# Will this change to a Trainium2 kernel pass its check?

The kernel runs 4 model parts in a row (lintf, samvit, mingru, tinystar) on the 8 cores of one Trainium2 chip. It is written with Tile and Bass and kept as a source tree under src/, which a build step joins into one file. The check builds it, runs it in the instruction-level simulator with the race detector on, and compares the outputs with a reference. The source before the change passes.

## The change

~~~diff
--- a/src/common/norm.py
+++ b/src/common/norm.py
@@ -2,7 +2,8 @@
 def statistics(p, x, chunks, stat, mean, root, eps, ready):
     dve, rows = p.dve, x.shape[0]
     for i, c in enumerate(chunks):
-        m = dve.after(ready).bn_stats(stat[:rows, i, :], x[:, c])
+        part = x[(slice(None), *c)] if isinstance(c, tuple) else x[:, c]
+        m = dve.after(ready).bn_stats(stat[:rows, i, :], part)
     m = dve.after(m).bn_aggr(mean[:rows, :], stat[:rows, : len(chunks), :])
     m = dve.after(m).tensor_scalar(root[:rows, :], mean[:rows, 1:2], eps, None, ALU.add)
     return p.pool.after(m).tensor_tensor(root[:rows, :], root[:rows, :], p.t("half")[:rows, :], ALU.pow)
--- a/src/samvit/attend.py
+++ b/src/samvit/attend.py
@@ -19,11 +19,11 @@
         chain(p, p.bank[b].ap[:, 0:384], [(t("flip"), t("s.hank")[:, par::2, :])], part="first")
 def norm(p, side):
     t, cols = p.t, p.t("s.cols")
-    x = t("s.x").rearrange("p a f -> p (a f)")
-    m = p.dve.tensor_copy(t("s.x"), t("l.pair")[:, bass.ds(side, 1), :])
-    spin(p, 4, 2, m)
-    root = statistics(p, x, C.CHUNKS, t("stat"), t("mean"), t("root")[:, 0:1], C.EPS, m)
-    xn = centred(p, t("s.xn")[:, 0:512], x, t("mean"), t("root")[:, 0:1], root)
+    x = t("l.pair")[:, bass.ds(side, 1), :]
+    root = statistics(p, x, [(slice(None), c) for c in C.CHUNKS], t("stat"), t("mean"), t("root")[:, 0:1], C.EPS, None)
+    xn = centred(p, t("s.xn")[:, 0:512].rearrange("p (a f) -> p a f", a=1), x, t("mean"), t("root")[:, 0:1], root)
+    p.dve.tensor_copy(t("s.x"), x)
+    spin(p, 4, 3)
     turned = turn(p, t("s.xn")[:, 0:512], (1, 0), (REPEATED[4:6], REPEATED[0:4]), xn)[::-1]
     marks = []
     for lane, bank, tiles in ((p.dve, 0, range(0, 4)), (p.act, 1, range(4, 6))):
--- a/src/schedule.py
+++ b/src/schedule.py
@@ -76,7 +76,7 @@
             p.stream.through("m.up", after=pieces.here)
             ready = ahead(p)
             t_keys.turn(p, range(0, 12), (4, 5, 6, 7), t_keys.double(p))
-            warm.spin(p, 1, 7)
+            warm.spin(p, 1, 4)
             g = m_scan.stage(p, pieces, ready)
             trail = exchange.scatter(p, "trail", t("m.gT"), t("m.g"), g)
             p.stream.through("m.down", after=trail.here)
~~~

## Review

The change moves the copy of l.pair into s.x behind the statistics in src/samvit/attend.py and alters two spin counts. What does the whole of attend.py show about s.x, l.pair, spin and the order of norm's calls?

~~~text
$ cat -n src/samvit/attend.py | sed -n '1,80p'
1	from concourse import bass
2	from src.common.isa import ALU, FN
3	from src.common.mm import bias_row, chain, cols_by, rows_by
4	from src.common.norm import centred, statistics
5	from src.common.turn import bf16, scaled, turn
6	from src.common.vectors import JOINED, REPEATED, SIX, columns
7	from src.common.warm import spin
8	from src.samvit import config as C
9	EVEN, ODD = 5, 6
10	Q_BANKS, K_BANKS = (2, 3, 7), (0, 1, 2)
11	def ahead(p):
12	    parts = [(p.t("s.wide"), JOINED), (p.t("s.wide"), SIX), (p.t("s.tall"), [slice(0, 128)])]
13	    columns(p, p.t("s.cols"), parts, 1, p.stream.mark("s.vec"), p.act)
14	def prepare(p):
15	    t = p.t
16	    p.act.engine.preload_act_table(FN.Exp)
17	    p.dve.tensor_scalar(t("s.half")[:2, :], t("s.rows")[:2, :], 0.5, None, ALU.mult)
18	    for par, b in enumerate((EVEN, ODD)):
19	        chain(p, p.bank[b].ap[:, 0:384], [(t("flip"), t("s.hank")[:, par::2, :])], part="first")
20	def norm(p, side):
21	    t, cols = p.t, p.t("s.cols")
22	    x = t("s.x").rearrange("p a f -> p (a f)")
23	    m = p.dve.tensor_copy(t("s.x"), t("l.pair")[:, bass.ds(side, 1), :])
24	    spin(p, 4, 2, m)
25	    root = statistics(p, x, C.CHUNKS, t("stat"), t("mean"), t("root")[:, 0:1], C.EPS, m)
26	    xn = centred(p, t("s.xn")[:, 0:512], x, t("mean"), t("root")[:, 0:1], root)
27	    turned = turn(p, t("s.xn")[:, 0:512], (1, 0), (REPEATED[4:6], REPEATED[0:4]), xn)[::-1]
28	    marks = []
29	    for lane, bank, tiles in ((p.dve, 0, range(0, 4)), (p.act, 1, range(4, 6))):
30	        for n, i in enumerate(tiles):
31	            m = scaled(p, lane, t("s.hT")[:, i, :], bf16(p.bank[bank])[:, n * 128 : n * 128 + 128],
32	                       C.column(cols, C.TILES_A, i, C.GAIN_A), C.column(cols, C.TILES_A, i, C.BIAS_A), turned[bank])
33	        p.bank[bank].free = m
34	        marks.append(m)
35	    return marks
36	def project(p, hT):
37	    t, cols = p.t, p.t("s.cols")
38	    vb = p.bank[4]
39	    for j in range(3):
40	        s = slice(j * 128, j * 128 + 128)
41	        qb, kb = p.bank[Q_BANKS[j]], p.bank[K_BANKS[j]]
42	        q = chain(p, qb.ap[:, 0:128], cols_by(t("s.hT"), t("s.wq"), s), [hT, qb.free])
43	        q = p.dve.after(q).tensor_scalar(t("s.qT")[:, j, :], qb.ap[:, 0:128], cols[:, C.BIAS_Q + j : C.BIAS_Q + j + 1], C.SCALE, ALU.add, ALU.mult)
44	        k = chain(p, kb.ap[:, 0:128], cols_by(t("s.hT"), t("s.wk"), s), kb.free)
45	        k = p.act.after(k).activation(t("s.kT")[:, j, :], kb.ap[:, 0:128], FN.Identity, bias=cols[:, C.BIAS_K + j : C.BIAS_K + j + 1])
46	        qb.free, kb.free = q, k
47	    v = chain(p, vb.ap[:, 0:384], rows_by(t("s.hT"), t("s.wv"), slice(0, 384)) + [bias_row(p, t("s.rows"), C.ROW_V, slice(0, 384), 128)])
48	    v = p.dve.after(v).tensor_copy(t("s.v"), vb.ap[:, 0:384].rearrange("p (h f) -> p h f", h=6))
49	    vb.free = v
50	    p.stream.through("s.up2", after=hT[0])
51	    return [q, k], v
52	def stage(p, side):
53	    return project(p, norm(p, side))
~~~

attend.py shows s.x filled by p.dve from l.pair at the run-time index side, and spin ordered behind that copy by m. What do statistics and centred in norm.py run on, and do their slices accept a three-dimensional x?

~~~text
$ cat -n src/common/norm.py | sed -n '1,60p'
1	from src.common.isa import ALU, FN
2	def statistics(p, x, chunks, stat, mean, root, eps, ready):
3	    dve, rows = p.dve, x.shape[0]
4	    for i, c in enumerate(chunks):
5	        m = dve.after(ready).bn_stats(stat[:rows, i, :], x[:, c])
6	    m = dve.after(m).bn_aggr(mean[:rows, :], stat[:rows, : len(chunks), :])
7	    m = dve.after(m).tensor_scalar(root[:rows, :], mean[:rows, 1:2], eps, None, ALU.add)
8	    return p.pool.after(m).tensor_tensor(root[:rows, :], root[:rows, :], p.t("half")[:rows, :], ALU.pow)
9	def centred(p, out, x, mean, root, mark):
10	    rows = x.shape[0]
11	    return p.dve.after(mark).tensor_scalar(out, x, mean[:rows, 0:1], root[:rows, :], ALU.subtract, ALU.mult)
12	def centred_halves(p, out, pair, mean, root, shift, mark):
13	    rows = out.shape[0]
14	    low = p.dve.after(mark).tensor_scalar(out[:, 0:512], pair[:, 0, :], mean[:rows, 0:1], root[:rows, :], ALU.subtract, ALU.mult)
15	    m = p.act.after(mark).activation(shift[:rows, :], mean[:rows, 0:1], FN.Identity, scale=root[:rows, :])
16	    m = p.act.after(m).activation(shift[:rows, :], shift[:rows, :], FN.Identity, scale=-1.0)
17	    high = p.act.after(m).activation(out[:, 512:768], pair[:, 1, 0:256], FN.Identity, bias=shift[:rows, :], scale=root[:rows, :])
18	    return [low, high]
19	def mean_square(p, x, junk, total, root, eps, ready):
20	    rows, n = x.shape[0], x.shape[1]
21	    m = p.act.after(ready).activation(junk, x, FN.Square, accum_out=total[:rows, :])
22	    m = p.dve.after(m).tensor_scalar(root[:rows, :], total[:rows, :], 1.0 / n, eps, ALU.mult, ALU.add)
23	    return p.pool.after(m).tensor_tensor(root[:rows, :], root[:rows, :], p.t("half")[:rows, :], ALU.pow)
~~~

Here the open point is the spin routine: what do its arguments mean, which bank does it write, and what does it do without a mark?

~~~text
$ cat -n src/common/warm.py | sed -n '1,60p'
1	def spin(p, bank, count, after=None):
2	    ident = p.t("ident")
3	    wide = ident.rearrange("p (a n) -> p a n", a=1).to_broadcast([128, 4, 128])
4	    out = p.bank[bank].ap.rearrange("p (a n) -> p a n", a=4)
5	    for i in range(count):
6	        lane = p.pe.after(after, p.bank[bank].free)
7	        m = (lane if i == count - 1 else lane.quiet).matmul(out, ident, wide, start=True, stop=True)
8	    return m
~~~

statistics runs on DVE at norm.py lines 5 to 7 and on Pool at line 8, centred on DVE at line 11, and warm.py lines 6 and 7 make only the last spin matmul non-quiet, waiting on after and bank.free. What does schedule.py show around norm's caller, side, l.pair and spin(p, 1, 7)?

~~~text
$ cat -n src/schedule.py | sed -n '1,80p'
1	from contextlib import ExitStack
2	from src.common import consts, exchange, outputs, slots, warm
3	from src.common.isa import ALU, FN
4	from src.common.program import Program
5	from src.lintf import attend as l_attend
6	from src.lintf import loads as l_loads
7	from src.lintf import mix as l_mix
8	from src.lintf import mlp as l_mlp
9	from src.lintf import plan as l_plan
10	from src.mingru import loads as m_loads
11	from src.mingru import mlp as m_mlp
12	from src.mingru import plan as m_plan
13	from src.mingru import scan as m_scan
14	from src.mingru import windows as m_windows
15	from src.samvit import attend as s_attend
16	from src.samvit import loads as s_loads
17	from src.samvit import mlp as s_mlp
18	from src.samvit import plan as s_plan
19	from src.samvit import scores as s_scores
20	from src.tinystar import attend as t_attend
21	from src.tinystar import keys as t_keys
22	from src.tinystar import loads as t_loads
23	from src.tinystar import mlp as t_mlp
24	from src.tinystar import plan as t_plan
25	from src.tinystar import query as t_query
26	from src.tinystar import total as t_total
27	PLAN = [*consts.PLAN, *slots.PLAN, *l_plan.PLAN, *s_plan.PLAN, *m_plan.PLAN, *t_plan.PLAN]
28	def fill(p, core):
29	    first, second = s_loads.batches(p, core)
30	    m_own, m_late = m_loads.batches(p)
31	    vec, kn, vn, t_first, t_late = t_loads.batches(p, core)
32	    for batches in (first, second, m_own[1:], [kn], m_own[:1], [vec], m_late, t_first, [vn], t_late):
33	        p.stream.add(batches)
34	def ahead(p):
35	    ready = m_scan.ahead(p)
36	    t_query.ahead(p)
37	    p.dve.tensor_scalar(p.t("t.eighth"), p.t("t.rows")[0:2, :], 0.125, None, ALU.mult)
38	    return ready
39	def run(tc, ins, outs):
40	    with ExitStack() as stack, tc.manual_schedule():
41	        p = Program(tc, ins, outs, PLAN, stack)
42	        t, nc = p.t, p.nc
43	        p.stream.add(l_loads.batches(p))
44	        side = nc.vector.snap(nc.vector.partition_id() // 4)
45	        p.gathered = slots.gathered(p)
46	        with p.section("lintf"):
47	            p.stream.through("l.rows2")
48	            core = nc.sync.partition_id()
49	            fill(p, core)
50	            consts.make(p)
51	            nc.gpsimd.remote_dma_hostgen_rebase()
52	            k, mine = l_attend.stage(p)
53	            states = exchange.gather(p, "states", t("l.states"), t("l.mine").rearrange("p j f -> p (j f)"), mine)
54	            p.stream.through("s.rows", after=states.here)
55	            y = l_mlp.stage(p, l_mix.stage(p, k, states))
56	            warm.spin(p, 0, 10)
57	            rows = exchange.swap(p, "rows", t("l.pair")[:, 0, :], t("l.pair")[:, 1, :], y)
58	            p.stream.through("s.far", after=rows.here)
59	        with p.section("samvit"):
60	            s_attend.ahead(p)
61	            s_attend.prepare(p)
62	            qk, v = s_attend.stage(p, side)
63	            m_windows.prepare(p)
64	            mT = s_scores.stage(p, qk, v)
65	            heads = exchange.swap(p, "heads", t("s.other"), t("s.mT").rearrange("p j r -> p (j r)"), mT)
66	            p.stream.through("s.down1", after=heads.here)
67	            s_mlp.early(p, mT)
68	            part = s_mlp.stage(p, heads)
69	            exchange.to_first(p, "y0", [(p.gathered["y0"], t("l.pair")[:, 1, :])], None)
70	            halves = exchange.scatter(p, "halves", t("s.halves"), t("s.part"), part, "R (m S j) c -> S (R m j) c", m=4, j=4)
71	            p.stream.through("m.gate", after=halves.here)
72	        with p.section("mingru"):
73	            p.act.engine.preload_act_table(FN.Silu)
74	            piece = m_windows.stage(p, None)
75	            pieces = exchange.gather(p, "pieces", t("m.pieces"), t("m.piece").rearrange("p k r -> p (k r)"), piece)
76	            p.stream.through("m.up", after=pieces.here)
77	            ready = ahead(p)
78	            t_keys.turn(p, range(0, 12), (4, 5, 6, 7), t_keys.double(p))
79	            warm.spin(p, 1, 7)
80	            g = m_scan.stage(p, pieces, ready)
~~~

schedule.py line 44 snaps side on nc.vector, line 57 passes both halves of l.pair to a swap, and line 69 sends l.pair again. How does exchange.py make engines wait for swapped rows, and who writes them?

~~~text
$ cat -n src/common/exchange.py | sed -n '1,80p'
1	from concourse.libnrt import CoreAddress, get_dma_mask_from_physical, logical_to_physical_core_id
2	from concourse.replica_groups import get_cc_xor_peer_info
3	from src.common.isa import GROUP
4	from src.common.lanes import Mark
5	CORES_PER_NODE = 128
6	TO_FIRST = 4 * 16 + 4 * 8
7	class Sent:
8	    def __init__(self, here, there):
9	        self.here, self.there = here, there
10	def _semaphores(p, name):
11	    return [p.tc.alloc_semaphore(f"{name}_{end}", fresh=True) for end in ("in", "out")]
12	def _track(p, arrived, n, dst, sent, m, src):
13	    p.foreign += [(arrived, n, dst), (sent, m, src)]
14	    return Sent(Mark(sent, m), Mark(arrived, n))
15	def flat(marks):
16	    if isinstance(marks, (list, tuple)):
17	        return [m for part in marks for m in flat(part)]
18	    return [] if marks is None else [marks]
19	def _broadcast(p, name, dst, src, ready, **how):
20	    arrived, sent = _semaphores(p, name)
21	    pool, last = p.nc.gpsimd, flat(ready)
22	    p.pool.after(last[:-1])
23	    if not p.entered:
24	        how["bir_kernel_barrier"], p.entered = GROUP, True
25	    trigger = pool.remote_dma_broadcast_einops(dst, src, remote_sem=arrived, local_sem=sent, **how)
26	    if last:
27	        trigger.wait_op(last[-1].sem, last[-1].count, "sem-ge")
28	    return _track(p, arrived, trigger.ins.remote_sem_inc(), dst, sent, pool.remote_dma_broadcast_local_sem_inc, src)
29	def gather(p, name, every, mine, ready):
30	    return _broadcast(p, name, every, mine, ready, repeat="R p f -> S p R f")
31	def scatter(p, name, out, mine, ready, pattern="R p S f -> S p R f", **sizes):
32	    return _broadcast(p, name, out, mine, ready, rearrange=pattern, sizes=sizes or None)
33	def swap(p, name, theirs, mine, ready):
34	    arrived, sent = _semaphores(p, name)
35	    pool = p.nc.gpsimd
36	    for arm in pool.switch_core_id(n=CORES_PER_NODE):
37	        peer = get_cc_xor_peer_info(arm.logical, 4)
38	        pool.wait_ge(ready.sem, ready.count)
39	        pool.remote_dma(theirs, mine, remote_sem=arrived, local_sem=sent, pid=peer.peer_pid, routing_id=peer.peer_routing_id, dma_engine_mask=peer.peer_dma_mask)
40	    n = bin(peer.peer_dma_mask).count("1")
41	    return _track(p, arrived, n, theirs, sent, n, mine)
42	def to_first(p, name, pieces, ready):
43	    arrived, sent = _semaphores(p, name)
44	    pool = p.nc.gpsimd
45	    for arm in pool.switch_core_id(n=CORES_PER_NODE):
46	        rank = arm.logical % 8
47	        here, there = (logical_to_physical_core_id(k) for k in (arm.logical, arm.logical - rank))
48	        first, mask = CoreAddress.from_physical(there), get_dma_mask_from_physical(here, there)
49	        for m in flat(ready):
50	            pool.wait_ge(m.sem, m.count)
51	        for gathered, mine in pieces:
52	            pool.remote_dma(gathered[:, rank, :], mine, remote_sem=arrived, local_sem=sent, pid=first.pnc, routing_id=first.rid, dma_engine_mask=mask)
53	        own = len(pieces) * bin(mask).count("1")
54	        if rank:
55	            pool.nop().then_inc(arrived, len(pieces) * TO_FIRST)
56	        if own < len(pieces) * 16:
57	            pool.nop().then_inc(sent, len(pieces) * 16 - own)
58	    for gathered, mine in pieces:
59	        p.foreign += [(arrived, len(pieces) * TO_FIRST, gathered), (sent, len(pieces) * 16, mine)]
~~~

exchange.py shows line 13, and line 59 for to_first, adding to p.foreign the semaphores, counts and memory of transfers; swap puts no wait on DVE itself. exchange.py leaves open who consumes p.foreign. What do program.py's section, stream, foreign and bank definitions wait for when a section such as lintf ends?

~~~text
$ cat -n src/common/program.py | sed -n '1,80p'
1	from contextlib import contextmanager
2	from src.common.arena import Arena
3	from src.common.lanes import EPOCH, Lane
4	from src.common.stream import Stream
5	class Bank:
6	    def __init__(self, ap):
7	        self.ap, self.free = ap, None
8	class Program:
9	    def __init__(self, tc, ins, outs, plan, stack):
10	        self.tc, self.nc = tc, tc.nc
11	        nc = tc.nc
12	        self.ins = {k: v[tuple(slice(None) for _ in v.shape)] for k, v in ins.items()}
13	        self.outs = [v[:, :] for v in outs]
14	        engines = dict(pe=nc.tensor, act=nc.scalar, dve=nc.vector, pool=nc.gpsimd)
15	        self.lanes = {k: Lane(k, e, tc.alloc_semaphore("lane_" + k)) for k, e in engines.items()}
16	        self.pe, self.act, self.dve, self.pool = (self.lanes[k] for k in engines)
17	        self.arena = Arena(tc, plan, stack)
18	        self.pairs = self.arena.pairs
19	        self.bank = [Bank(self.pairs[i // 2][:, i % 2, :]) for i in range(8)]
20	        self.stream = Stream(self)
21	        self.entered = False
22	    def t(self, name):
23	        return self.arena.ap(name)
24	    @contextmanager
25	    def section(self, name):
26	        done = {}
27	        EPOCH[0] += 1
28	        with self.tc.tile_critical(name=name, done=done):
29	            for lane in self.lanes.values():
30	                lane.begin()
31	            for bank in self.bank:
32	                bank.free = None
33	            self.stream.begin()
34	            self.finished, self.foreign = {}, []
35	            yield
36	            self.stream.finish(done)
37	            for sem, count, ap in self.foreign:
38	                done.setdefault((sem, count), []).append(whole(ap))
39	            for lane in self.lanes.values():
40	                assert lane.covered, f"{name}: the last instructions of {lane.name} raise nothing"
41	                if lane.count:
42	                    late = [whole(a) for n, a in lane.touched.items() if n not in self.finished]
43	                    done.setdefault((lane.sem, lane.count), []).extend(late)
44	            for tensor, mark in self.finished.values():
45	                done.setdefault((mark.sem, mark.count), []).append(tensor)
46	    def finish(self, ap, mark):
47	        self.finished[ap.tensor.name] = (whole(ap), mark)
48	def whole(ap):
49	    t = ap.tensor
50	    return t[tuple(slice(None) for _ in t.shape)]
~~~

program.py lines 36 to 45 pass transfers to tile_critical's done at a section's end. Hazard one: s.x is now written late. Which lines read, write or place s.x, l.pair and s.xn?

~~~text
$ grep -rnE 's\.x\b|l\.pair|s\.xn' src
src/samvit/mlp.py:13:    t, x = p.t, p.t("s.x").rearrange("p a f -> p (a f)")
src/samvit/mlp.py:29:    xn = centred_halves(p, t("s.xn"), p.pairs[RESIDUAL][:, :, :], t("mean"), t("root")[:, 0:1], t("root")[:, 1:2], root)
src/samvit/mlp.py:30:    turned = turn(p, t("s.xn"), (6, 0), (SIX[4:6], SIX[0:4]), xn)
src/samvit/plan.py:23:        ("s.x", (128, 1, 512), BF16),
src/samvit/plan.py:24:        ("s.xn", (128, 768), BF16),
src/samvit/attend.py:22:    x = t("s.x").rearrange("p a f -> p (a f)")
src/samvit/attend.py:23:    m = p.dve.tensor_copy(t("s.x"), t("l.pair")[:, bass.ds(side, 1), :])
src/samvit/attend.py:26:    xn = centred(p, t("s.xn")[:, 0:512], x, t("mean"), t("root")[:, 0:1], root)
src/samvit/attend.py:27:    turned = turn(p, t("s.xn")[:, 0:512], (1, 0), (REPEATED[4:6], REPEATED[0:4]), xn)[::-1]
src/schedule.py:57:            rows = exchange.swap(p, "rows", t("l.pair")[:, 0, :], t("l.pair")[:, 1, :], y)
src/schedule.py:69:            exchange.to_first(p, "y0", [(p.gathered["y0"], t("l.pair")[:, 1, :])], None)
src/common/slots.py:5:    ("l.pair", (128, 2, 512), BF16),
src/lintf/mlp.py:34:    return p.dve.after(m).tensor_copy(t("l.pair")[:, 1, :], bank.ap)
~~~

Five lines in src name l.pair, and src/samvit/mlp.py is the reader of s.x besides attend.py. On which engine and after which mark does mlp.py read s.x?

~~~text
$ cat -n src/samvit/mlp.py | sed -n '1,60p'
1	from src.common.gelu import up_gelu
2	from src.common.isa import ALU, FN
3	from src.common.mm import bias_row, chain
4	from src.common.norm import centred_halves, statistics
5	from src.common.turn import bf16, scaled, turn
6	from src.common.vectors import SIX
7	from src.common.warm import spin
8	from src.samvit import config as C
9	RESIDUAL, PARTIAL = 1, 2
10	def halves(p, pair):
11	    return [p.pairs[pair][:, 0, :], p.pairs[pair][:, 1, 0:256]]
12	def early(p, mT):
13	    t, x = p.t, p.t("s.x").rearrange("p a f -> p (a f)")
14	    for c, out in enumerate(halves(p, RESIDUAL)):
15	        cols = C.COLS[c]
16	        steps = [(t("ident"), x[:, C.CHUNKS[c]]), bias_row(p, t("s.rows"), C.ROW_O, cols, 128)]
17	        steps += [(t("s.mT")[:, k, :], t("s.own")[:, k, cols], mT) for k in range(3)]
18	        chain(p, out, steps, [p.bank[2].free, p.bank[3].free], part="first")
19	def projected(p, heads):
20	    t = p.t
21	    other = t("s.other").rearrange("p (k r) -> p k r", k=3)
22	    for c, out in enumerate(halves(p, RESIDUAL)):
23	        x1 = chain(p, out, [(other[:, k, :], t("s.far")[:, k, C.COLS[c]]) for k in range(3)], [heads.there, p.stream.mark("s.far")], part="next")
24	    return x1
25	def norm(p, x1):
26	    t, cols = p.t, p.t("s.cols")
27	    row = p.pairs[RESIDUAL][:, :, :].rearrange("p a f -> p (a f)")[:, 0:768]
28	    root = statistics(p, row, C.COLS, t("stat"), t("mean"), t("root")[:, 0:1], C.EPS, x1)
29	    xn = centred_halves(p, t("s.xn"), p.pairs[RESIDUAL][:, :, :], t("mean"), t("root")[:, 0:1], t("root")[:, 1:2], root)
30	    turned = turn(p, t("s.xn"), (6, 0), (SIX[4:6], SIX[0:4]), xn)
31	    marks = []
32	    for lane, bank, m0, tiles in ((p.dve, 0, turned[1], range(0, 4)), (p.act, 6, turned[0], range(4, 6))):
33	        for n, k in enumerate(tiles):
34	            m = scaled(p, lane, t("s.h2T")[:, k, :], bf16(p.bank[bank])[:, n * 128 : n * 128 + 128],
35	                       C.column(cols, C.TILES_M, k, C.GAIN_M), C.column(cols, C.TILES_M, k, C.BIAS_M), m0)
36	        p.bank[bank].free = m
37	        marks.append(m)
38	    xh = p.act.after(xn).activation(t("s.xh"), row, FN.Copy, scale=0.5)
39	    return marks, xh
40	def stage(p, heads):
41	    t = p.t
42	    p.act.engine.preload_act_table(FN.Gelu_apprx_tanh)
43	    x1 = projected(p, heads)
44	    spin(p, 4, 6)
45	    h2, xh = norm(p, x1)
46	    p.stream.through("t.vec", after=h2[0])
47	    hid = up_gelu(p, t("s.hid"), t("s.h2T"), t("s.up"), t("s.cols"), C.BIAS_UP, (0, 1, 6, 7), h2, [p.stream.mark("s.up0", "s.up1", "s.up2")] * 3)
48	    for c, out in enumerate(halves(p, PARTIAL)):
49	        steps = [bias_row(p, t("s.half"), C.ROW_DOWN, C.COLS[c], 128)]
50	        steps += [(t("s.hid")[:, j, :], t("s.down")[:, j, C.COLS[c]], hid[j], p.stream.mark(f"s.down{j // 6}")) for j in range(12)]
51	        m = chain(p, out, steps, p.bank[4 + c].free)
52	        m = p.dve.after(m, xh).tensor_tensor(t("s.part")[:, C.COLS[c]], out, t("s.xh")[:, C.COLS[c]], ALU.add)
53	    return m
~~~

mlp.py line 16 reads s.x by PE in early, after PE waited on later DVE marks through hT in attend.py line 42. Hazard two: does bn_stats accept a three-dimensional input at a run-time index, and where does lib define it?

~~~text
$ grep -rnE 'def bn_stats|def tensor_scalar\b|def bn_aggr|bn_stats.*(shape|max|dim|FMAX)|BN_STATS' lib/concourse
(library or docs, not printed)
~~~

The three-dimensional input stays open. Hazard three is section entry, with first touches such as l.pair by bn_stats. What do docs say of tile_critical and of done at section entry?

~~~text
$ grep -rnE 'tile_critical|done=|manual_schedule' docs
(library or docs, not printed)
~~~

docs 02-tile.md line 149 opens how Tile and the kernel share ordering with done. Are waits at section entry set per engine or per instruction, and does the first reader of l.pair in the section matter?

~~~text
$ cat -n docs/trainium-docs/programming-models/02-tile.md | sed -n '116,170p'
(library or docs, not printed)
~~~

By 02-tile.md line 153, in a section with done Tile has a body instruction wait for the earlier work on whichever tensors that instruction touches, so the first reader of l.pair likely needs no special role. Does chain in mm.py make PE wait for the hT marks?

~~~text
$ cat -n src/common/mm.py | sed -n '1,45p'
1	def chain(p, out, steps, ready=None, part=None):
2	    for i, (a, b, *marks) in enumerate(steps):
3	        last = i == len(steps) - 1
4	        lane = p.pe.after(ready, marks)
5	        m = (lane if last else lane.quiet).matmul(out, a, b, start=part != "next" and i == 0, stop=last, skip_group_check=part is not None)
6	    return m
7	def rows_by(xT, w, cols):
8	    return [(xT[:, k, :], w[:, k, cols]) for k in range(xT.shape[1])]
9	def cols_by(xT, w, cols):
10	    return [(w[:, k, cols], xT[:, k, :]) for k in range(xT.shape[1])]
11	def bias_row(p, stack, i, cols, rows):
12	    n = i + 1
13	    return (p.t("ident")[:n, i : i + 1].to_broadcast([n, rows]), stack[:n, cols])
14	def bias_col(p, stack, i, cols, rows):
15	    n = i + 1
16	    return (stack[:n, cols], p.t("ident")[:n, i : i + 1].to_broadcast([n, rows]))
~~~

mm.py line 4 answers yes: chain waits on ready, so attend.py line 42 puts PE behind the hT marks. The three-dimensional input to bn_stats remains unsettled by any line read. Does the check accept the changed kernel?

## Verdict

1. The change makes bn_stats and centred read l.pair directly at side, copies s.x after centred, drops the spin's mark, and alters two spin counts.
2. Arrival of l.pair: 02-tile.md line 153 has Tile make a body instruction wait for earlier work on its tensors; exchange.py line 13 and program.py lines 37 and 38 list the swap. The first reader becomes bn_stats, still on DVE, whose register holds side (schedule.py line 44).
3. s.x: mlp.py line 16 reads it on PE. The copy precedes the DVE scaled instructions, whose marks reach PE through attend.py line 42 and mm.py line 4. This read stays ordered. 02-tile.md line 154 covers aliases of s.x from the earlier section.
4. Bank 4 and PE: warm.py lines 6 and 7 have an unmarked spin wait on bank.free alone; the section entry clears it (program.py lines 31 and 32), and Tile orders the earlier users. The shorter spin on bank 1 gives no mark that schedule.py line 79 keeps.
5. Weighing most and still open: bn_stats on [128, 1, n] after slicing a run-time slice. dve_rust.pyi describes [P, n]; no line read refuses the singleton dimension, and the element order is the same. It likely works.

Forecast: passes.

## The check

~~~text
tile_stack_lintf_samvit_mingru_tinystar.py: 46 modules, 1577 lines
Relative error of output 0 in the simulator: 2.730e-03
Relative error of output 1 in the simulator: 4.127e-03
Relative error of output 2 in the simulator: 5.168e-03
Relative error of output 3 in the simulator: 6.173e-03
1 passed
~~~

## What the pass rests on

The check passed, so bn_stats takes the three-dimensional run-time slice. The copy's safety now rests on its place ahead of DVE marks that PE awaits. Which waits on DVE does src/samvit/scores.py give PE before early?

~~~text
$ cat -n src/samvit/scores.py | sed -n '1,60p'
1	from src.common.isa import ALU, FN, X
2	from src.common.turn import bf16
3	from src.common.warm import spin
4	from src.samvit.attend import EVEN, ODD
5	MIX = 7
6	def scores(p, par, qk):
7	    t, lo, bank = p.t, par * 64, p.bank[(EVEN, ODD)[par]]
8	    for j in range(3):
9	        lane = p.pe.after(qk)
10	        m = (lane if j == 2 else lane.quiet).matmul(bank.ap[:, j * 128 : j * 128 + 128], t("s.qT")[lo : lo + 64, j, :], t("s.kT")[lo : lo + 64, j, :], start=False, stop=True, skip_group_check=True)
11	    return m
12	def softmax(p, par, m):
13	    t, bank = p.t, p.bank[(EVEN, ODD)[par]]
14	    s = bank.ap[:, 0:384].rearrange("p (j r) -> p j r", j=3)
15	    top, total, pr = t("s.top")[:, par, :], t("s.sum")[:, par, :], t("s.pr")[:, par, :, :]
16	    m = p.dve.after(m).tensor_reduce(top, s, X, ALU.max, negate=True)
17	    for j in range(3):
18	        m = p.act.after(m).activation(pr[:, j, :], s[:, j, :], FN.Exp, bias=top[:, j : j + 1], accum_out=total[:, j : j + 1])
19	    bank.free = m
20	    return m
21	def normalise(p, par, m):
22	    t = p.t
23	    total, pr = t("s.sum")[:, par, :], t("s.pr")[:, par, :, :]
24	    m = p.dve.after(m).reciprocal(total, total)
25	    marks = [p.dve.after(m).tensor_scalar(pr[:, j, :], pr[:, j, :], total[:, j : j + 1], None, ALU.mult) for j in range(3)]
26	    return marks
27	def mixed(p, par, marks, v):
28	    t, lo, bank = p.t, par * 64, p.bank[par]
29	    dst = bf16(bank)[:, 0:384].rearrange("p (j r) -> p j r", j=3)
30	    for j in range(3):
31	        lane = p.pe.after(marks[j], bank.free)
32	        m = (lane if j == 2 else lane.quiet).transpose(dst[:, j, :], t("s.pr")[:, par, j, :], t("ident"))
33	    if par == 0:
34	        m = p.dve.after(m).tensor_copy(t("s.prT")[:, par, :, :], dst)
35	    else:
36	        m = p.act.after(m).copy(t("s.prT")[:, par, :, :], dst)
37	    bank.free = m
38	    return m
39	def stage(p, qk, v):
40	    t, out = p.t, p.bank[MIX].ap[:, 0:384].rearrange("p (j r) -> p j r", j=3)
41	    raw = [scores(p, par, qk) for par in range(2)]
42	    spin(p, 4, 6)
43	    raised = [softmax(p, par, raw[par]) for par in range(2)]
44	    turned = [mixed(p, 0, normalise(p, 0, raised[0]), v)]
45	    spin(p, 4, 3)
46	    turned.append(mixed(p, 1, normalise(p, 1, raised[1]), v))
47	    spin(p, 4, 3)
48	    for par in range(2):
49	        for j in range(3):
50	            lane = p.pe.after(turned[par], v, p.bank[MIX].free)
51	            last = par == 1 and j == 2
52	            m = (lane if last else lane.quiet).matmul(out[par * 64 : par * 64 + 64, j, :], t("s.v")[:, 2 * j + par, :], t("s.prT")[:, par, j, :], start=True, stop=True)
53	    return p.dve.after(m).tensor_copy(t("s.mT"), out)
~~~

For the way of failing, earlier contents of s.x's bytes matter: which plans in src pack tensors into region act, and from which start?

~~~text
$ grep -rnE 'pack\("act"' src
src/tinystar/plan.py:30:    *pack("act", 2048, (A, S), [
src/samvit/plan.py:22:    *pack("act", 0, (A, M), [
src/samvit/plan.py:27:    *pack("act", 4096, (A, M), [
src/samvit/plan.py:37:    *pack("act", 11392, (A, M), [
src/mingru/plan.py:25:    *pack("act", 0, (A, T), [("m.y1", (64, 768), BF16)]),
src/mingru/plan.py:26:    *pack("act", 2048, (A, M), [
src/mingru/plan.py:32:    *pack("act", 5120, (A, M), [
src/mingru/plan.py:40:    *pack("act", 12288, (A, T), [
src/lintf/plan.py:20:    *pack("act", 0, (A, M), [
~~~

The lintf tensors among them may lie on s.x's bytes: which names, shapes and regions does src/lintf/plan.py list?

~~~text
$ grep -rnE 'pack\(|"l\.' src/lintf/plan.py
5:    *pack("const", 1024, (A, M), [
6:        ("l.wide_a", (2, 512), BF16),
7:        ("l.tall", (16, 128), BF16),
8:        ("l.cols", (128, 32), F32),
9:        ("l.rows", (5, 512), BF16),
11:    *pack("recv", 16640, (A, M), [("l.wide_m", (2, 512), BF16)]),
12:    *pack("w1", 0, (A, M), [
13:        ("l.wk", (128, 4, 512), BF16),
14:        ("l.wv", (128, 4, 512), BF16),
15:        ("l.wq", (128, 4, 512), BF16),
16:        ("l.wo", (128, 4, 512), BF16),
17:        ("l.up", (128, 4, 2048), BF16),
18:        ("l.down", (128, 16, 512), BF16),
20:    *pack("act", 0, (A, M), [
21:        ("l.x", (128, 512), BF16),
22:        ("l.xn", (128, 512), BF16),
23:        ("l.hT", (128, 4, 128), BF16),
24:        ("l.low", (128, 512), F32),
25:        ("l.exp", (128, 512), F32),
26:        ("l.k", (128, 512), BF16),
27:        ("l.v", (128, 8, 65), BF16),
28:        ("l.mine", (128, 4, 65), BF16),
29:        ("l.state", (128, 4, 65), BF16),
30:        ("l.qT", (128, 4, 128), BF16),
31:        ("l.den", (128, 2, 4, 1), F32),
32:        ("l.mix", (128, 8, 64), BF16),
33:        ("l.mT", (128, 4, 128), BF16),
34:        ("l.h2T", (128, 4, 128), BF16),
35:        ("l.hid", (128, 16, 128), BF16),
~~~

scores.py line 53 makes the copy to s.mT the last DVE mark there, and lintf's plan.py line 21 puts l.x at the start of act, where s.x lies. What does the check say when s.x is copied behind that DVE mark?

The change keeps no mark of the copy to s.x. Its safety rests on its place on DVE ahead of the scaled instructions in attend.py line 31, whose marks PE awaits through hT at line 42 before early reads s.x in mlp.py line 16. The patch issues the same copy at the start of early, after every DVE mark that PE has awaited; mT guards the third step of the chain, not the first. PE should likely reach its first matmul before the copy and read bytes that l.x left there.

~~~diff
--- a/src/samvit/attend.py
+++ b/src/samvit/attend.py
@@ -22,7 +22,7 @@
     x = t("l.pair")[:, bass.ds(side, 1), :]
     root = statistics(p, x, [(slice(None), c) for c in C.CHUNKS], t("stat"), t("mean"), t("root")[:, 0:1], C.EPS, None)
     xn = centred(p, t("s.xn")[:, 0:512].rearrange("p (a f) -> p a f", a=1), x, t("mean"), t("root")[:, 0:1], root)
-    p.dve.tensor_copy(t("s.x"), x)
+    p.late_copy = lambda: p.dve.tensor_copy(t("s.x"), x)
     spin(p, 4, 3)
     turned = turn(p, t("s.xn")[:, 0:512], (1, 0), (REPEATED[4:6], REPEATED[0:4]), xn)[::-1]
     marks = []
--- a/src/samvit/mlp.py
+++ b/src/samvit/mlp.py
@@ -11,6 +11,7 @@
     return [p.pairs[pair][:, 0, :], p.pairs[pair][:, 1, 0:256]]
 def early(p, mT):
     t, x = p.t, p.t("s.x").rearrange("p a f -> p (a f)")
+    p.late_copy()
     for c, out in enumerate(halves(p, RESIDUAL)):
         cols = C.COLS[c]
         steps = [(t("ident"), x[:, C.CHUNKS[c]]), bias_row(p, t("s.rows"), C.ROW_O, cols, 128)]
~~~

The run likely stops with a bad read: a PE matmul at mm.py line 5 reads s.x while its bytes were last written through l.x, so the message says potentially conflicting; otherwise a data race on s.x.

~~~text
tile_stack_lintf_samvit_mingru_tinystar.py: 46 modules, 1578 lines
E   concourse.bass_interp.WorkerFailure: Worker process crashed during simulation: 1 (exit code 1), 2 (exit code 1), 3 (exit code 1), 4 (exit code 1), 5 (exit code 1), 6 (exit code 1), 7 (exit code 1), 8 (exit code 1)
E   Worker 1 raised RuntimeError: Attempt to read data for sbuf tensor timed_kernel/s.x_1612 (id: 90) accessed memory that's potentially conflicting with
E     - timed_kernel/l.x_97 (debug: Some(OpDebugInfo(OpDebugInfoData { op_name: None, tensorizer_id: None, filename: Some("tile_stack_lintf_samvit_mingru_tinystar.py"), lineno: Some(59), bass_funcname: Some("common_arena__Arena.ap"), kernel_name: Some("test_tile_stack_lintf_samvit_mingru_tinystar:timed_kernel"), 
E    [len(self.mem_ids) = 142]
E   caused by RuntimeError: in instruction I-1614: OpDebugInfo(OpDebugInfoData { op_name: None, tensorizer_id: None, filename: Some("tile_stack_lintf_samvit_mingru_tinystar.py"), lineno: Some(94), bass_funcname: Some("common_lanes__Lane.issue"), kernel_name: Some("test_tile_stack_lintf_samvit_mingru_tinystar:timed_kernel"), 
E   (The other workers' errors are in this exception's `raised`, and on stderr.)
1 failed
~~~

## Why

In src/samvit/attend.py the changed norm issues the copy from l.pair into s.x on DVE and keeps no mark of it. The copy still stands ahead of the DVE scaled instructions, and PE awaits the last of their marks through hT in project, before early in src/samvit/mlp.py reads s.x. The changed kernel passed. With the copy alone moved to the start of early, worker 1 reported a read of s.x potentially conflicting with l.x. The runs do not isolate the direct reads of l.pair or the two spin counts.

In these runs s.x held where its copy stood on DVE ahead of scaled instructions whose last mark PE awaited before early, and failed where the copy came behind every DVE mark that PE awaited before its first matmul in early.

Read before the verdict: src/samvit/attend.py:1-80, src/common/norm.py:1-60, src/common/warm.py:1-60, src/schedule.py:1-80, src/common/exchange.py:1-80, src/common/program.py:1-80, src/samvit/mlp.py:1-60, docs/trainium-docs/programming-models/02-tile.md:116-170, src/common/mm.py:1-45.
